# Will this change to a Trainium2 kernel pass its check?

The kernel runs 3 model parts in a row (pythia410, gru, glmedge) on the 8 cores of one Trainium2 chip. It is written with Tile and Bass and kept as a source tree under src/, which a build step joins into one file. The check builds it, runs it in the instruction-level simulator with the race detector on, and compares the outputs with a reference. The source before the change passes.

## The change

~~~diff
--- a/src/common/fold.py
+++ b/src/common/fold.py
@@ -1,9 +1,10 @@
 from src.common.names import ACT, ALU
-def fold(L, w, gain, *after, act=0):
+def fold(L, w, gain, *after, act=0, used=None):
     marks = []
     for lane, js in ((L.dve, range(len(w) - act)), (L.act, range(len(w) - act, len(w)))):
         lane.wait(*after)
         for j in js:
+            lane.wait(used and used[j])
             if lane is L.act:
                 ins = lane.eng.activation(w[j], w[j], ACT.Copy, scale=gain[:, j:j + 1])
             else:
--- a/src/pythia410/prepare.py
+++ b/src/pythia410/prepare.py
@@ -28,9 +28,10 @@
     bank = ring.take(pe)
     pe.wait(k.ready, *m.vec_in[0], *m.wqkv_in, *m.brow_in)
     out = bank.f32(3, P)
-    chain(pe, out, [(m.vecb[:, 8 + j:9 + j].to_broadcast([P, P]), m.wqkv[:, :, j, :]) for j in range(KT)], last=False)
+    used = [pe.mark(chain(pe, out, [(m.vecb[:, 8 + j:9 + j].to_broadcast([P, P]), m.wqkv[:, :, j, :])], first=(j == 0), last=False)) for j in range(KT)]
     a = pe.mark(chain(pe, out, [(k.ones[0:1, :], m.brow[:])], first=False))
-    m.wqkv_ready = fold(L, [m.wqkv[:, :, j, :] for j in range(KT)], m.vec[:, 0:KT], a, ready, act=2)
+    m.wqkv_ready = fold(L, [m.wqkv[:, :, j, :] for j in range(KT)], m.vec[:, 0:KT], ready, act=2, used=used)
+    dve.wait(a)
     m.bqkv_in = dve.mark(dve.eng.tensor_copy(m.bqkv[:].rearrange("p a e -> p (a e)"), bank.f32(384)))
     bank.free = (m.bqkv_in,)
 def up(L, m, ring):
--- a/src/schedule.py
+++ b/src/schedule.py
@@ -26,22 +26,22 @@
 def begin(w):
     L, S, Q, k, p, ring = w.L, w.S, w.Q, w.k, w.p, w.ring
     loads.own_tokens(p, S, w.pi, w.pid)
+    S.lane.wait(p.wqkv_in[2])
     loads.up_weights(p, S, w.pi)
     loads.vectors(p, S, w.pi, 1)
     table(L, p, k)
-    p.warmed = warm(L, ring, 7, p.xin[:, 1, 0:128], p.xin[:, 1, 0:512], *p.x_in[1])
+    p.warmed = warm(L, ring, 5, p.xin[:, 1, 0:128], p.xin[:, 1, 0:512], *p.x_in[1])
     norm(L, p, k, 0)
+    prepare.angles(L, p, k, ring)
     consts.rest(L, k)
     first(L, p, k, ring, 0)
 def prepares(w):
     L, k, p, ring = w.L, w.k, w.p, w.ring
     prepare.qkv(L, p, k, ring)
     yield 0.0
-    prepare.angles(L, p, k, ring)
+    prepare.constants(L, p, k)
     yield 0.0
     prepare.up(L, p, ring)
-    yield 0.0
-    prepare.constants(L, p, k)
     yield 0.0
 def others(w):
     L, k, v, g, e = w.L, w.k, w.v, w.g, w.e
@@ -165,8 +165,8 @@
     e_loads.out_weights(e, S, w.ei, p.xT_done[4])
     yield 0.0
 ORDER = (
-    ("NPNPN FF N TTTP FFW UUUU POL FFFF X LW",
-     "FLO BB F BBBB UU FF BBBBB UUX L BBBBBBBBB",
+    ("NPNPN FF N TTTP FF FFFF UU BB UU O BBBB L X L",
+     "FF L O BBBB UU B FF UUX L BBBBBBBBB",
      "FFFF O F L BB F BBBB UU FF BBBB C B UUC KKLLL BBBBBBBBB",
      "X FFFFFFFF GGGGG F B C B F M BBBBBBBB FF RGGT UU BBBB CO B GGG BBBB R GG BBBBB UUXL",
      "RR FFFFFFFF R GGR B C B K BBBB BBBB BBBB C B K BBBBBBBBB",
~~~

## Review

Nothing has been printed yet beyond the change itself, which touches src/common/fold.py, src/pythia410/prepare.py and src/schedule.py. This opens src/schedule.py from its first line: what do begin, prepares and the generators before the ORDER table do, and in which order are they driven?

~~~text
$ cat -n src/schedule.py | sed -n '1,80p'
1	from src.common import consts
2	from src.common.weave import play
3	from src.glmedge import attend as e_attend
4	from src.glmedge import loads as e_loads
5	from src.glmedge import prepare as e_prepare
6	from src.glmedge import project as e_project
7	from src.glmedge.output import output
8	from src.gru import loads as g_loads
9	from src.gru import mlp as g_mlp
10	from src.gru import prepare as g_prepare
11	from src.gru import steps
12	from src.gru.config import GROUPS
13	from src.pythia410 import attend, loads, prepare
14	from src.pythia410.down import down
15	from src.pythia410.ln import first, norm, norms, send, spread, warm
16	from src.pythia410.qkv import qkv
17	from src.pythia410.total import total
18	from src.pythia410.up import table, up
19	def first_loads(w):
20	    p, S, Q = w.p, w.S, w.Q
21	    loads.vectors(p, S, w.pi, 0)
22	    loads.biases(p, S, w.pi)
23	    loads.angles(p, S, w.pi)
24	    loads.first_tokens(p, Q, w.pi)
25	    loads.qkv_weights(p, Q, w.pi)
26	def begin(w):
27	    L, S, Q, k, p, ring = w.L, w.S, w.Q, w.k, w.p, w.ring
28	    loads.own_tokens(p, S, w.pi, w.pid)
29	    loads.up_weights(p, S, w.pi)
30	    loads.vectors(p, S, w.pi, 1)
31	    table(L, p, k)
32	    p.warmed = warm(L, ring, 7, p.xin[:, 1, 0:128], p.xin[:, 1, 0:512], *p.x_in[1])
33	    norm(L, p, k, 0)
34	    consts.rest(L, k)
35	    first(L, p, k, ring, 0)
36	def prepares(w):
37	    L, k, p, ring = w.L, w.k, w.p, w.ring
38	    prepare.qkv(L, p, k, ring)
39	    yield 0.0
40	    prepare.angles(L, p, k, ring)
41	    yield 0.0
42	    prepare.up(L, p, ring)
43	    yield 0.0
44	    prepare.constants(L, p, k)
45	    yield 0.0
46	def others(w):
47	    L, k, v, g, e = w.L, w.k, w.v, w.g, w.e
48	    g_loads.vectors(v, w.S, w.gi, w.pid)
49	    e_loads.vectors(v, w.S, w.ei)
50	    yield 0.0
51	    e_prepare.tables(L, e)
52	    e_loads.angles(e, w.S, w.ei)
53	    yield 0.0
54	    v.turn(L, w.ring.take(L.pe), k.ident, k.ready)
55	    yield from g_prepare.state(L, g, v, k, w.ring)
56	    yield from e_prepare.rotation(L, e, k)
57	def fronts(w):
58	    L, p, k, ring = w.L, w.p, w.k, w.ring
59	    for c in range(5):
60	        yield from qkv(L, p, k, ring, c)
61	        for t in (2 * c, 2 * c + 1):
62	            yield from attend.peaks(L, p, k, ring, t)
63	def spreads(w):
64	    for c in range(1, 5):
65	        yield from spread(w.L, w.p, c)
66	def ups(w):
67	    for c in range(5):
68	        yield from up(w.L, w.p, w.k, w.ring, c)
69	def tables(w):
70	    table(w.L, w.p, w.k)
71	    yield 0.0
72	def fillers(w):
73	    while True:
74	        warm(w.L, w.ring, 2, w.k.ident[:], w.k.wide[:], w.k.rest)
75	        yield 0.5
76	def backs(w):
77	    L, p, k, ring = w.L, w.p, w.k, w.ring
78	    stages = (attend.shift, attend.weights, attend.mix)
79	    for c in range(5):
80	        ts = (2 * c, 2 * c + 1)
~~~

Lines 36 to 45 show prepares yielding after qkv, angles, up and constants, and lines 34 and 35 show begin calling consts.rest before first. The rest of the file holds the ORDER table and its letters: which generator does each letter stand for, and what does each string drive?

~~~text
$ cat -n src/schedule.py | sed -n '76,155p'
76	def backs(w):
77	    L, p, k, ring = w.L, w.p, w.k, w.ring
78	    stages = (attend.shift, attend.weights, attend.mix)
79	    for c in range(5):
80	        ts = (2 * c, 2 * c + 1)
81	        for f, t in [(f, t) for f in stages for t in ts] if c < 4 else [(f, t) for t in ts for f in stages]:
82	            yield from f(L, p, k, ring, t)
83	        yield from attend.turn_mix(L, p, k, ring, c)
84	        yield from down(L, p, ring, w.X, c)
85	def late_sends(w):
86	    for c in range(1, 5):
87	        send(w.p, w.X, c, w.p.recv_in[0] if c == 4 else None)
88	        yield 0.0
89	def close(w):
90	    for c in range(5):
91	        yield from total(w.L, w.p, w.k, w.ring, w.X, w.Q, c, w.y0d)
92	def gru_steps(w):
93	    for c in range(4):
94	        yield from steps.drive(w.L, w.g, w.k, w.p.xg, w.p.xg_in, c)
95	        for s in (2 * c, 2 * c + 1):
96	            yield from steps.step(w.L, w.g, w.X, s)
97	def gru_rows(w):
98	    L, g, k, ring = w.L, w.g, w.k, w.ring
99	    def project(n):
100	        yield from g_mlp.project(L, g, w.v, ring, w.X, w.p.odd, *GROUPS[n])
101	    def center(n):
102	        yield from g_mlp.center(L, g, k, ring, *GROUPS[n])
103	    def narrow(n):
104	        yield from g_mlp.narrow(L, g, k, ring, w.X, w.Q, w.y1d[n], *GROUPS[n])
105	    def widen(n):
106	        yield from g_mlp.widen(L, g, k, ring, w.X, *GROUPS[n])
107	    yield from project(0)
108	    yield from center(0)
109	    yield from widen(0)
110	    yield from project(1)
111	    yield from narrow(0)
112	    yield from g_mlp.first(L, g, k, ring, w.X, w.e.yg[:])
113	    yield from center(1)
114	    yield from widen(1)
115	    yield from project(2)
116	    yield from center(2)
117	    yield from narrow(1)
118	    yield from widen(2)
119	    yield from project(3)
120	    yield from center(3)
121	    yield from widen(3)
122	    yield from narrow(2)
123	    yield from narrow(3)
124	def glm_keys(w):
125	    for q in range(6):
126	        yield from e_prepare.keys(w.L, w.e, w.k, w.ring, q)
127	def glm(w):
128	    L, e, k, ring = w.L, w.e, w.k, w.ring
129	    yield from e_project.rms(L, e, w.v, k, ring, w.pid, w.g.yg_in)
130	    yield from e_project.project(L, e, ring)
131	    yield from e_project.rotate(L, e, k, ring)
132	    yield from e_attend.scores(L, e, k, ring)
133	    yield from e_attend.soft(L, e, k, ring)
134	    yield from e_attend.mix(L, e, ring, w.X)
135	    yield from output(L, e, k, ring, w.X, w.Q, w.pid, w.y2d)
136	def later_loads(w):
137	    S, p, g, e = w.S, w.p, w.g, w.e
138	    S.longest, S.ahead = 512, 8
139	    S.lane.wait(p.land_in[1])
140	    loads.down_weights(p, S, w.pi)
141	    yield 0.0
142	    g_loads.recurrent(g, S, w.gi, w.pid)
143	    yield 0.0
144	    loads.columns(p, S, w.pi, w.pid)
145	    for q in range(2):
146	        e_loads.keys(e, S, w.ei, q)
147	    yield 0.0
148	    g_loads.mlp(g, S, w.gi)
149	    yield 0.0
150	    S.ahead = 4
151	    S.lane.wait(p.recv_in[0])
152	    e_loads.kv_weights(e, S, w.ei)
153	    yield 0.0
154	    S.ahead = 2
155	    for q in range(2, 6):
~~~

Lines 36 to 45 show prepares yielding after qkv, angles, up and constants, in that order. This opens src/pythia410/prepare.py: which marks do angles, constants, qkv and up wait for, and which marks do they leave for later readers?

~~~text
$ cat -n src/pythia410/prepare.py | sed -n '1,80p'
1	from src.common.fold import fold
2	from src.common.names import ALU, BF16, P
3	from src.common.pe import chain, turn
4	from src.pythia410.config import KT, NT, T
5	def constants(L, m, k):
6	    m.ones_in = L.pool.mark(L.pool.eng.memset(m.va[:, :, :, 64:65], 1.0))
7	    L.act.wait(k.ready)
8	    k.wide_in = L.act.mark(L.act.eng.copy(k.ident32[:], k.ident[:]))
9	    for h in range(2):
10	        ins = L.act.eng.copy(m.qk[64:66, 2 + h, :], k.ident[64:66, 64 + h:65 + h].to_broadcast([2, T]))
11	    m.pick_in = L.act.mark(ins)
12	def angles(L, m, k, ring):
13	    pe, dve = L.pe, L.dve
14	    bank = ring.take(pe)
15	    pe.wait(k.ready, *m.csr_in)
16	    out = bank.bf16(BF16, 16, NT)
17	    for a in range(2):
18	        for n in range(8):
19	            ins = turn(pe, out[:, 8 * a + n, :], m.csr[:, a, n:1024:8], k.ident)
20	    a = pe.mark(ins)
21	    dve.wait(a)
22	    m.cs_in = dve.mark(dve.eng.tensor_copy(m.cs[:].rearrange("p a n t -> p (a n) t"), out))
23	    bank.free = (m.cs_in,)
24	def qkv(L, m, k, ring):
25	    pe, dve = L.pe, L.dve
26	    dve.wait(*m.vec_in[0])
27	    ready = dve.mark(dve.eng.tensor_copy(m.vec[:, 0:16], m.vecb[:, 0:16]))
28	    bank = ring.take(pe)
29	    pe.wait(k.ready, *m.vec_in[0], *m.wqkv_in, *m.brow_in)
30	    out = bank.f32(3, P)
31	    chain(pe, out, [(m.vecb[:, 8 + j:9 + j].to_broadcast([P, P]), m.wqkv[:, :, j, :]) for j in range(KT)], last=False)
32	    a = pe.mark(chain(pe, out, [(k.ones[0:1, :], m.brow[:])], first=False))
33	    m.wqkv_ready = fold(L, [m.wqkv[:, :, j, :] for j in range(KT)], m.vec[:, 0:KT], a, ready, act=2)
34	    m.bqkv_in = dve.mark(dve.eng.tensor_copy(m.bqkv[:].rearrange("p a e -> p (a e)"), bank.f32(384)))
35	    bank.free = (m.bqkv_in,)
36	def up(L, m, ring):
37	    pe, dve = L.pe, L.dve
38	    dve.wait(*m.vec_in[1])
39	    ready = dve.mark(dve.eng.tensor_copy(m.vec[:, 16:38], m.vecb[:, 16:38]))
40	    bank = ring.take(pe)
41	    pe.wait(*m.vec_in[1], *m.wup_in)
42	    out = bank.f32(4)
43	    for h in range(4):
44	        ins = chain(pe, out[:, h:h + 1], [(m.wup[:, j, h:512:4], m.vecb[:, 24 + j:25 + j]) for j in range(KT)])
45	    a = pe.mark(ins)
46	    dve.wait(a, ready)
47	    b = dve.mark(dve.eng.tensor_tensor(m.bup[:], out, m.vec[:, 32:36], op=ALU.add))
48	    dve.eng.tensor_tensor(m.bout[:], m.vec[:, 36:37], m.vec[:, 37:38], op=ALU.add)
49	    bank.free = (b,)
50	    m.wup_ready = fold(L, [m.wup[:, j, :] for j in range(KT)], m.vec[:, 16:16 + KT], a, ready, act=2)
~~~

Lines 7 and 8 of prepare.py show constants copying k.ident into k.ident32 on L.act after k.ready, and line 29 shows qkv waiting for k.ready and three lists of input marks; line 50 shows up calling fold with a. The schedule print stopped at line 155: which letter of ORDER drives which generator?

~~~text
$ cat -n src/schedule.py | sed -n '154,232p'
154	    S.ahead = 2
155	    for q in range(2, 6):
156	        e_loads.keys(e, S, w.ei, q)
157	        yield 0.0
158	        if q == 3:
159	            e_loads.values(e, S, w.ei)
160	            yield 0.0
161	            e_loads.q_weights(e, S, w.ei, 0, *p.xT_in[4], p.xT_done[3])
162	            yield 0.0
163	    e_loads.q_weights(e, S, w.ei, 1)
164	    yield 0.0
165	    e_loads.out_weights(e, S, w.ei, p.xT_done[4])
166	    yield 0.0
167	ORDER = (
168	    ("NPNPN FF N TTTP FFW UUUU POL FFFF X LW",
169	     "FLO BB F BBBB UU FF BBBBB UUX L BBBBBBBBB",
170	     "FFFF O F L BB F BBBB UU FF BBBB C B UUC KKLLL BBBBBBBBB",
171	     "X FFFFFFFF GGGGG F B C B F M BBBBBBBB FF RGGT UU BBBB CO B GGG BBBB R GG BBBBB UUXL",
172	     "RR FFFFFFFF R GGR B C B K BBBB BBBB BBBB C B K BBBBBBBBB",
173	     "GGGGG LLL RR FF C KK FF U R GG UUU"),
174	    ("AC E R FFF R GGG FFF GG RR B FFF E BBBBBB E EE FFF EE R EEE GG BB B E RRR EE R E L E BBBBBB E R",),
175	    ("BB E B E BBBBB R BBBB RR EEE R R CC W",),
176	    ("R",),
177	)
178	def parts(w):
179	    chains = dict(P=prepares(w), N=norms(w.L, w.p, w.k, w.ring), F=fronts(w), U=ups(w), X=spreads(w), B=backs(w), C=close(w), T=late_sends(w), O=others(w), G=gru_steps(w), R=gru_rows(w), W=fillers(w), A=tables(w),
180	                  M=g_prepare.mlp(w.L, w.g, w.v, w.ring), K=glm_keys(w), E=glm(w), L=later_loads(w))
181	    rows = [*w.y0d[0:2]], [*w.y0d[2:4], *w.y1d[0:2]], [w.y0d[4], w.y1d[2], w.y2d], [w.y1d[3]]
182	    begin(w)
183	    for lines, done in zip(ORDER, rows, strict=True):
184	        play(chains, *lines)
185	        yield done
~~~

Lines 31 to 33 of prepare.py show one chain of KT products followed by a bias product, and the change splits that chain with first and marks each piece. Where are chain, fold, mark, wait and take defined in src, on which lines?

~~~text
$ grep -rnE 'def (chain|fold|mark|wait|take|warm|first|norm|table|play|rest|spread|send|norms|turn|basic)\b|^class ' src
src/gru/mlp.py:80:def first(L, m, k, ring, X, yg):
src/gru/plan.py:4:def table():
src/common/arena.py:4:class Arena:
src/common/arena.py:18:    def table(self, prefix, rows, at, life=(0, 9)):
src/common/banks.py:2:class Bank:
src/common/banks.py:28:class Ring:
src/common/banks.py:33:    def take(self, pe):
src/common/stream.py:1:class Stream:
src/common/lanes.py:1:class Lane:
src/common/lanes.py:4:    def mark(self, ins):
src/common/lanes.py:12:    def wait(self, *marks):
src/common/lanes.py:17:class Lanes:
src/common/weave.py:5:def play(chains, *lines):
src/common/consts.py:2:def table():
src/common/consts.py:11:def rest(L, k):
src/common/vectors.py:4:def table():
src/common/vectors.py:6:class Vectors:
src/common/vectors.py:14:    def turn(self, L, bank, ident, ready):
src/common/fold.py:2:def fold(L, w, gain, *after, act=0):
src/common/exchange.py:1:class Channel:
src/common/pe.py:1:def chain(pe, out, pairs, first=True, last=True):
src/common/pe.py:5:def turn(pe, out, in_, ident):
src/common/point.py:5:class ToFirst:
src/common/point.py:10:    def send(self, source, block, src, *after):
src/pythia410/ln.py:5:def norm(L, m, k, j):
src/pythia410/ln.py:25:def first(L, m, k, ring, j):
src/pythia410/ln.py:34:def norms(L, m, k, ring):
src/pythia410/ln.py:43:def warm(L, ring, n, w, x, *after):
src/pythia410/ln.py:50:def send(m, X, c, *after):
src/pythia410/ln.py:52:def spread(L, m, c):
src/pythia410/up.py:4:def table(L, m, k):
src/build.py:43:class Module:
~~~

The ORDER lines 168 to 173 and parts lines 179 to 184 give letters to generators, and the grep lists the definitions in src/common. This opens src/common/lanes.py: does wait accept a value of None or a falsy argument, and what does it issue for a mark?

~~~text
$ cat -n src/common/lanes.py | sed -n '1,50p'
1	class Lane:
2	    def __init__(self, tc, eng, name):
3	        self.eng, self.sem, self.n, self.seen, self.last = eng, tc.alloc_semaphore(f"lane_{name}"), 0, {}, -1
4	    def mark(self, ins):
5	        at = int(ins.ins.name.split("-")[1])
6	        if at <= self.last:
7	            raise ValueError(f"{ins.ins.name} is marked behind I-{self.last}")
8	        self.last = at
9	        ins.then_inc(self.sem, 1)
10	        self.n += 1
11	        return self.sem, self.n
12	    def wait(self, *marks):
13	        for sem, n in filter(None, marks):
14	            if self.seen.get(sem.num, 0) < n:
15	                self.eng.wait_ge(sem, n)
16	                self.seen[sem.num] = n
17	class Lanes:
18	    def __init__(self, tc, name=""):
19	        nc = tc.nc
20	        for k, eng in (("pe", nc.tensor), ("act", nc.scalar), ("dve", nc.vector), ("pool", nc.gpsimd), ("sp", nc.sync)):
21	            setattr(self, k, Lane(tc, eng, name + k))
~~~

The grep placed fold at line 2 of src/common/fold.py, which the change edits. What does each lane of fold wait for before its first product, and what does fold return as marks?

~~~text
$ cat -n src/common/fold.py | sed -n '1,30p'
1	from src.common.names import ACT, ALU
2	def fold(L, w, gain, *after, act=0):
3	    marks = []
4	    for lane, js in ((L.dve, range(len(w) - act)), (L.act, range(len(w) - act, len(w)))):
5	        lane.wait(*after)
6	        for j in js:
7	            if lane is L.act:
8	                ins = lane.eng.activation(w[j], w[j], ACT.Copy, scale=gain[:, j:j + 1])
9	            else:
10	                ins = lane.eng.tensor_scalar(w[j], w[j], gain[:, j:j + 1], None, op0=ALU.mult)
11	        marks += [lane.mark(ins)] if js else []
12	    return marks
~~~

The grep placed norm, first, norms, warm, send and spread in src/pythia410/ln.py. Which engines do these use, what does each wait for, and which marks does warm return?

~~~text
$ cat -n src/pythia410/ln.py | sed -n '1,75p'
1	from src.common.names import ALU, BF16, P
2	from src.common.norms import power
3	from src.common.pe import turn
4	from src.pythia410.config import EPS, KT, D
5	def norm(L, m, k, j):
6	    dve, x = L.dve, m.xin[:, j, :]
7	    e = dve.eng
8	    dve.wait(*m.x_in[j])
9	    e.bn_stats(m.st[:, j, 0, :], x[:, 0:512])
10	    a = dve.mark(e.bn_stats(m.st[:, j, 1, :], x[:, 512:1024]))
11	    dve.wait(a)
12	    a = dve.mark(e.bn_aggr(m.mv[:, j, :], m.st[:, j].rearrange("p a s -> p (a s)")))
13	    dve.wait(a)
14	    dve.wait(power(L, k, m.rs[:, j:j + 1], m.mv[:, j, 1:2], EPS), m.warmed if j == 1 else None)
15	    m.xh_in[j] = dve.mark(e.tensor_scalar(x, x, m.mv[:, j, 0:1], m.rs[:, j:j + 1], op0=ALU.subtract, op1=ALU.mult))
16	def turned(L, m, k, ring, j):
17	    pe, bank = L.pe, ring.take(L.pe)
18	    pe.wait(m.xh_in[j], k.ready)
19	    out = bank.bf16(BF16, KT, P)
20	    for i in range(KT):
21	        ins = turn(pe, out[:, i, :], m.xin[:, j, i:D:KT], k.ident)
22	    m.xh_done[j] = pe.mark(ins)
23	    L.act.wait(m.xh_done[j])
24	    return bank, out
25	def first(L, m, k, ring, j):
26	    bank, out = turned(L, m, k, ring, j)
27	    m.xT_in[0][j] = L.act.mark(L.act.eng.copy(m.xT[0][:, :, j * P:(j + 1) * P], out))
28	    bank.free = (m.xT_in[0][j],)
29	def own(L, m, k, ring):
30	    bank, out = turned(L, m, k, ring, 2)
31	    for i in range(4):
32	        m.xs_in[i + 1] = L.act.mark(L.act.eng.copy(m.xs[:, i], out[:, :, 32 * i:32 * i + 32]))
33	    bank.free = (m.xs_in[4],)
34	def norms(L, m, k, ring):
35	    norm(L, m, k, 1)
36	    yield 0.0
37	    first(L, m, k, ring, 1)
38	    yield 0.5
39	    norm(L, m, k, 2)
40	    yield 0.0
41	    own(L, m, k, ring)
42	    yield 0.5
43	def warm(L, ring, n, w, x, *after):
44	    bank = ring.take(L.pe)
45	    L.pe.wait(*after)
46	    for _ in range(n):
47	        ins = L.pe.eng.matmul(bank.f32(512), w, x, start=True, stop=True)
48	    bank.free = (L.pe.mark(ins),)
49	    return bank.free[0]
50	def send(m, X, c, *after):
51	    m.land_in[c], _ = X.xhat.gather(m.land[:, c % 3], m.xs[:, c - 1], "R p k t -> S p R k t", m.xs_in[c], *after)
52	def spread(L, m, c):
53	    dve = L.dve
54	    dve.wait(m.land_in[c], m.xT_done.get(c - 2))
55	    dst = m.xT[c % 2][:].rearrange("p k (r t) -> p r k t", t=32)
56	    m.xT_in[c] = [dve.mark(dve.eng.tensor_copy(dst, m.land[:, c % 3]))] * 2
57	    yield 0.0
~~~

ORDER now places BB and BBBB before the second O and drops two W. src/pythia410/attend.py holds peaks, shift, weights, mix and turn_mix: how many yields has each, and which tiles, banks and marks does each need at issue?

~~~text
$ cat -n src/pythia410/attend.py | sed -n '1,80p'
1	from src.common.names import ACT, ALU, AX, BF16, FAR, P
2	from src.common.pe import turn
3	from src.pythia410.config import SCALE
4	def peaks(L, m, k, ring, t):
5	    pe, dve, j, ts = L.pe, L.dve, t % 2, slice(t * P, (t + 1) * P)
6	    nk = (t + 1) * P
7	    n_c = -(-nk // 512)
8	    for h in range(2):
9	        for c in range(n_c):
10	            n, out = min(512, nk - c * 512), m.mx[:, j, h, c:c + 1]
11	            bank = ring.take(pe)
12	            s = bank.f32(n)
13	            pe.wait(m.qk_in[t])
14	            a = pe.mark(pe.eng.matmul(s, m.qk[0:64, h, ts], m.qk[0:64, 2 + h, c * 512:c * 512 + n], start=True, stop=True))
15	            dve.wait(a, m.nm_free[j], k.rest)
16	            if c < n_c - 1 and c == 0:
17	                b = dve.mark(dve.eng.tensor_reduce(out, s, axis=AX.X, op=ALU.max, negate=True))
18	            else:
19	                last = c == n_c - 1
20	                first = m.mx[:, j, h, c - 1:c] if c else -FAR
21	                mask = k.wide[:, 512 - n:512] if last else k.wide[:, 0:1].to_broadcast([P, n])
22	                b = dve.mark(dve.eng.tensor_tensor_reduce(s, s, mask, -1.0, first, op0=ALU.add, op1=ALU.min, accum_out=m.nm[:, j, h:h + 1] if last else out))
23	            bank.free = (b,)
24	            if n_c > 1 and c < n_c - 1:
25	                dve.wait(b)
26	            m.nm_in[t] = b
27	            yield 0.03 + n * 0.0005
28	def shift(L, m, k, ring, t):
29	    pe, act, j, ts = L.pe, L.act, t % 2, slice(t * P, (t + 1) * P)
30	    bank = ring.take(pe)
31	    pe.wait(m.nm_in[t])
32	    out = bank.bf16(BF16, P)[64:66, :]
33	    m.nm_free[j] = a = pe.mark(turn(pe, out, m.nm[:, j, :], k.ident))
34	    act.wait(a)
35	    m.nm_in[t] = act.mark(act.eng.copy(m.qk[64:66, 0:2, ts], out.unsqueeze(1).to_broadcast([2, 2, P])))
36	    bank.free = (m.nm_in[t],)
37	    yield 0.07
38	def weights(L, m, k, ring, t):
39	    pe, act, ts = L.pe, L.act, slice(t * P, (t + 1) * P)
40	    for h in range(2):
41	        slot = 2 * (t % 2) + h
42	        for j0 in range(0, t + 1, 4):
43	            jn = min(4, t + 1 - j0)
44	            bank = ring.take(pe)
45	            s = bank.f32(jn, P)
46	            pe.wait(m.nm_in[t], m.pick_in, k.rest)
47	            for j in range(j0, j0 + jn):
48	                ins = pe.eng.matmul(s[:, j - j0, :], m.qk[0:66, 2 + h, j * P:(j + 1) * P], m.qk[0:66, h, ts], start=True, stop=(j != t))
49	                if j == t:
50	                    ins = pe.eng.matmul(s[:, j - j0, :], k.ident[:], k.mask[:], start=False, stop=True)
51	            a = pe.mark(ins)
52	            act.wait(a, m.pT_free[slot], *m.xh_done.values())
53	            m.pT_in[slot] = act.mark(act.eng.activation(m.pT[:, slot, j0:j0 + jn, :], s, ACT.Exp, scale=SCALE))
54	            bank.free = (m.pT_in[slot],)
55	            yield 0.06 * jn
56	def mix(L, m, k, ring, t):
57	    pe, dve, r = L.pe, L.dve, t % 2
58	    bank = ring.take(pe)
59	    o = bank.f32(2, 65)
60	    for h in range(2):
61	        slot = 2 * r + h
62	        pe.wait(m.pT_in[slot], m.v_in[t], m.ones_in)
63	        for j in range(t + 1):
64	            ins = pe.eng.matmul(o[:, h, :], m.pT[:, slot, j, :], m.va[:, j, h, :], start=(j == 0), stop=(j == t))
65	        m.pT_free[slot] = a = pe.mark(ins)
66	        if h == 0:
67	            yield 0.055 * (t + 1)
68	    dve.wait(a)
69	    b = dve.mark(dve.eng.reciprocal(m.rc[:, r, :], o[:, :, 64]))
70	    dve.wait(b, m.mix_free[r])
71	    b = dve.mark(dve.eng.tensor_tensor(m.mix[:, r], o[:, :, 0:64], m.rc[:, r, :].unsqueeze(2).to_broadcast([P, 2, 64]), op=ALU.mult))
72	    bank.free = (b,)
73	    m.mix_in[t] = b
74	    yield 0.055 * (t + 1)
75	def turn_mix(L, m, k, ring, c):
76	    pe, dve = L.pe, L.dve
77	    bank = ring.take(pe)
78	    out = bank.bf16(BF16, 2, P)
79	    for j in range(2):
80	        pe.wait(m.mix_in[2 * c + j])
~~~

Line 84 of schedule.py shows backs driving down after turn_mix, and line 14 imports it from src/pythia410/down.py. How many yields does down have, and which marks of up and of the exchange does it need at issue?

~~~text
$ cat -n src/pythia410/down.py | sed -n '1,50p'
1	from src.common.names import CORES, P
2	from src.common.pe import chain
3	from src.pythia410.config import CH
4	def down(L, m, ring, X, c):
5	    pe, act, r = L.pe, L.act, c % 2
6	    for dd in range(CORES // 2):
7	        bank = ring.take(pe)
8	        s = bank.f32(2, CH)
9	        pe.wait(m.mixT_in[c], m.hid_in[c], *m.wdn_in)
10	        for a in range(2):
11	            cols = slice((2 * dd + a) * P, (2 * dd + a + 1) * P)
12	            ins = chain(pe, s[:, a, :], [(m.wo[:, cols], m.mixT[:, r, :])] + [(m.wdn[:, i, cols], m.hid[:, r, i, :]) for i in range(4)])
13	            if a == 0:
14	                yield 0.62
15	        b = pe.mark(ins)
16	        act.wait(b, m.part_sent, m.cs_in)
17	        m.part_in[c] = act.mark(act.eng.copy(m.part[:, 2 * dd:2 * dd + 2, :], s))
18	        bank.free = (m.part_in[c],)
19	        yield 0.62
20	    m.mixT_free[r] = m.hid_free[r] = b
21	    m.recv_in[c], m.part_sent = X.part.swap(m.recv[:], m.part[:], "R p S t -> S p R t", m.part_in[c], m.xg_in.get(c - 1))
22	    yield 0.0
~~~

Open hazards: the S.lane wait on p.wqkv_in[2], and land slot 1 refilled at c = 4. Which lines in src build Stream, or place tensors at another's address?

~~~text
$ grep -rnE 'Stream\(|Lanes\(|Ring\(|clear|arena\.(place|at|table)|first_loads|life=|consts\.make' src
src/main.py:42:        w.ring, w.g.banks = Ring(banks[0:6]), banks[6:8]
src/main.py:50:    w.L = L = Lanes(tc)
src/main.py:51:    w.S, w.Q = Stream(tc, L.sp, "w", 16), Stream(tc, L.act, "v", 12)
src/main.py:54:    schedule.first_loads(w)
src/main.py:57:    consts.make(L, w.k)
src/gru/plan.py:13:    t, end = arena.table("g", table(), at)
src/schedule.py:19:def first_loads(w):
src/common/arena.py:18:    def table(self, prefix, rows, at, life=(0, 9)):
src/pythia410/plan.py:17:    f, mid = arena.table("p", front(), at, (0, 4))
src/pythia410/plan.py:18:    b, end = arena.table("p", back(), mid, (0, 5))
src/pythia410/plan.py:19:    b["csr"] = arena.place("p_csr", (NT, 2, 1024), BF16, at=arena.at("p_part"), life=(0, 0))
src/pythia410/plan.py:20:    b["xin"] = arena.place("p_xin", (P, 3, D), BF16, at=arena.at("p_pT"), life=(0, 0))
src/glmedge/plan.py:14:    t, end = arena.table("e", early(), at)
src/glmedge/plan.py:15:    u, _ = arena.table("e", [("sT", (P, 2, BG), F32), ("p", (BG, 257), F32), ("pb", (BG, 257), BF16)],
src/glmedge/plan.py:16:                          arena.at("e_kc"), (4, 9))
src/glmedge/plan.py:18:    t["y2b"] = arena.place("e_y2b", (48, 256), BF16, arena.at("p_xs"), (5, 9))
src/glmedge/plan.py:19:    t["y2T"] = arena.place("e_y2T", (P, 2, 48), BF16, arena.at("p_xs") + 512, (5, 9))
src/glmedge/plan.py:20:    t["wq"] = arena.place("e_wq", (P, KT, 512), BF16, arena.at("p_land"), (4, 9))
src/glmedge/plan.py:21:    t["wo"] = arena.place("e_wo", (P, KT, 256), BF16, arena.at("p_wup"), (5, 9))
src/glmedge/prepare.py:7:    m.cs_clear = pool.mark(g.memset(m.csb[:, 1:2], 0.0))
src/glmedge/prepare.py:8:    pool.wait(*a, m.cs_clear)
src/glmedge/loads.py:5:    m.cs_in = [stream.load(m.csb[r:64:2, a:a + 1], i[k].rearrange("o n -> n o"), m.cs_clear)
~~~

The grep gave S on L.sp and Q on L.act at main.py line 51, and showed csr under part and xin under pT. The attend.py print stopped at line 80. How many yields and which dve writes has turn_mix, the last piece of the B count before down?

~~~text
$ cat -n src/pythia410/attend.py | sed -n '75,95p'
75	def turn_mix(L, m, k, ring, c):
76	    pe, dve = L.pe, L.dve
77	    bank = ring.take(pe)
78	    out = bank.bf16(BF16, 2, P)
79	    for j in range(2):
80	        pe.wait(m.mix_in[2 * c + j])
81	        ins = turn(pe, out[:, j, :], m.mix[:, j].rearrange("p h e -> p (h e)"), k.ident)
82	    m.mix_free = [pe.mark(ins)] * 2
83	    dve.wait(m.mix_free[0], m.mixT_free[c % 2])
84	    m.mixT_in[c] = dve.mark(dve.eng.tensor_copy(m.mixT[:, c % 2, :], out.rearrange("p j t -> p (j t)")))
85	    bank.free = (m.mixT_in[c],)
86	    yield 0.13
~~~

turn_mix has one yield and writes mixT on dve. Does the changed kernel then build, run without a race and match the reference?

## Verdict

1. The change marks each of the KT bias products, moves angles into begin, puts constants before up, makes sp wait for p.wqkv_in[2] before up_weights, and reorders the first ORDER pair.
2. Fold: PE's final mark guarded the in-place writes before. Now used[j] marks the product that reads slice j; lanes.py 13 skips None for the other folds. start remains at j = 0, stop on the bias product, and dve waits for a before copying the bank.
3. The sp wait: Q issues wqkv on act in first_loads (main.py 54). S keeps its order of loads.
4. Overlays: csr lies under part, and down.py 16 waits for cs_in. xin lies under pT, and attend.py 52 waits for xh_done after the fourth N.
5. Counts of the pair stay F12, U8, B20, L4, O2, X2, N4, T3; P falls to three, matching prepares. L1 precedes down.
6. Weightiest: land slot 1 refilled at c = 4. X1 still precedes turn_mix on dve, which feeds down and recv_in[0], so the refill stays ordered. No hazard named here is left open.

Forecast: passes.

## The check

~~~text
tile_stack_pythia410_gru_glmedge.py: 40 modules, 1395 lines
Relative error of output 0 in the simulator: 3.566e-03
Relative error of output 1 in the simulator: 4.819e-03
Relative error of output 2 in the simulator: 5.914e-03
1 passed
~~~

## What the pass rests on

The check passed, with relative errors of 3.566e-03, 4.819e-03 and 5.914e-03. The choice under test is the index in the fold wait, because fold writes m.wqkv in place while PE is still multiplying by it. Does a wait for the first product alone, which keeps the order after the wqkv loads, make the race detector speak?

The wait on used[j] in src/common/fold.py holds the in-place write of wqkv slice j until the PE product that reads slice j is done. With used[0] for each slice, dve and act still start after the wqkv loads and the first product, but nothing orders their writes of slices 1 to KT - 1 after the PE reads of those slices. The final wait for a on dve comes after the folds, so it cannot repair this. The run should fail with a data race on wqkv.

~~~diff
--- a/src/common/fold.py
+++ b/src/common/fold.py
@@ -4,7 +4,7 @@
     for lane, js in ((L.dve, range(len(w) - act)), (L.act, range(len(w) - act, len(w)))):
         lane.wait(*after)
         for j in js:
-            lane.wait(used and used[j])
+            lane.wait(used and used[0])
             if lane is L.act:
                 ins = lane.eng.activation(w[j], w[j], ACT.Copy, scale=gain[:, j:j + 1])
             else:
~~~

The build likely succeeds, and the simulator likely stops with a RaceCondition between a PE matmul reading p_wqkv and an in-place dve or act write of the same slice.

~~~text
tile_stack_pythia410_gru_glmedge.py: 40 modules, 1395 lines
E   concourse.bass_interp.WorkerRaceCondition: Worker process crashed during simulation: 1 (exit code 1), 2 (exit code 1), 3 (exit code 1), 4 (exit code 1), 5 (exit code 1), 6 (exit code 1), 7 (exit code 1), 8 (exit code 1)
E   Worker 1 raised bass_rust.RaceCondition: Single-core race (core 0)
E   WRITE(timed_kernel/p_wqkv_107) without proper synchronization with prior op READ(timed_kernel/p_wqkv_107) which is PE instruction #31, but this WRITE is only synchronized with PE instructions through #30.
E   Prior Instruction I-338 :  PE Matmult out=[dt.float32@bank3_set:[[512, 128], [1, 384]]] in=[dt.bfloat16@timed_kernel/p_wqkv_107_set+128:[[3072, 128], [1024, 3], [1, 128]], dt.bfloat16@timed_kernel/p_vecb_113_set+9:[[38, 128], [0, 128]]] start_tensor_calc=False stop_tensor_calc=False tile_size=(128, 128) tile_position=(0, 0)  update:S[lane_pe]++1 layer=timed_kernel
E   Current Instruction I-349 : DVE TensorScalarPtr out=[dt.bfloat16@timed_kernel/p_wqkv_107_set+128:[[3072, 128], [1024, 3], [1, 128]]] in=[dt.bfloat16@timed_kernel/p_wqkv_107_set+128:[[3072, 128], [1024, 3], [1, 128]], dt.float32@timed_kernel/p_vec_114_set+1:[[38, 128], [1, 1]]] op0=AluOpType.mult reverse0=False op1=AluOpType.bypass reverse1=False apply_transpose=False is_tensor_scalar_addr=False is_scalar_tensor_tensor=False is_tensor_tensor_scan=False negate_second_output=False  layer=timed_kernel
E   Prior READ AP: PhysicalAccessPattern(ap=[[3072, 128], [1024, 3], [1, 128]], offset=128, dtype=dt.bfloat16, dynamic_ap_info=None, memref='timed_kernel/p_wqkv_107', memsetref='timed_kernel/p_wqkv_107_set', shape_register=None, bass_ap=None)
E   Current WRITE AP: PhysicalAccessPattern(ap=[[3072, 128], [1024, 3], [1, 128]], offset=128, dtype=dt.bfloat16, dynamic_ap_info=None, memref='timed_kernel/p_wqkv_107', memsetref='timed_kernel/p_wqkv_107_set', shape_register=None, bass_ap=None)
E   Shadow view of prior READ:98
E   Shadow view of current WRITE:98
E   Prior Instruction Traceback:
E     File "test_sim_stack_pythia410_gru_glmedge.py", line 1161, in test_tile_stack_pythia410_gru_glmedge
E       _rtest()
E     File "test_sim_stack_pythia410_gru_glmedge.py", line 867, in test_tile_stack_pythia410_gru_glmedge
E       _ret = tile_stack_pythia410_gru_glmedge_kernel(tc, ins, outs)
E     File "src/main.py:44, in tile_stack_pythia410_gru_glmedge_kernel
E       store(tc, w, schedule__parts(w), tensors)
E     File "src/main.py:65, in store
E       rows = next(parts)
E     File "src/schedule.py:184, in schedule__parts
E       common_weave__play(chains, *lines)
E     File "src/common/weave.py:7, in common_weave__play
E       if next(chains[letter], None) is None:
E     File "src/schedule.py:40, in schedule__prepares
E       pythia410_prepare__qkv(L, p, k, ring)
E     File "src/pythia410/prepare.py:31, in pythia410_prepare__qkv
E       used = [pe.mark(common_pe__chain(pe, out, [(m.vecb[:, 8 + j:9 + j].to_broadcast([common_names__P, common_names__P]), m.wqkv[:, :, j, :])], first=(j == 0), last=False)) for j in range(pythia410_config__KT)]
E     File "src/common/pe.py:3, in common_pe__chain
E       ins = pe.eng.matmul(out, w, x, start=(first and i == 0), stop=(last and i == len(pairs) - 1))
E   Current Instruction Traceback:
E     File "test_sim_stack_pythia410_gru_glmedge.py", line 1161, in test_tile_stack_pythia410_gru_glmedge
E       _rtest()
E     File "test_sim_stack_pythia410_gru_glmedge.py", line 867, in test_tile_stack_pythia410_gru_glmedge
E       _ret = tile_stack_pythia410_gru_glmedge_kernel(tc, ins, outs)
E     File "src/main.py:44, in tile_stack_pythia410_gru_glmedge_kernel
E       store(tc, w, schedule__parts(w), tensors)
E     File "src/main.py:65, in store
E       rows = next(parts)
E     File "src/schedule.py:184, in schedule__parts
E       common_weave__play(chains, *lines)
E     File "src/common/weave.py:7, in common_weave__play
...
E     File "src/common/fold.py:11, in common_fold__fold
E       ins = lane.eng.tensor_scalar(w[j], w[j], gain[:, j:j + 1], None, op0=common_names__ALU.mult)
E   caused by RuntimeError: in instruction I-349: OpDebugInfo(OpDebugInfoData { op_name: None, tensorizer_id: None, filename: Some("tile_stack_pythia410_gru_glmedge.py"), lineno: Some(840), bass_funcname: Some("common_fold__fold"), kernel_name: Some("test_tile_stack_pythia410_gru_glmedge:timed_kernel"), 
E   (The other workers' errors are in this exception's `raised`, and on stderr.)
1 failed
~~~

## Why

In src/common/fold.py each in-place write of m.wqkv slice j on dve or act waits for used[j], the lane_pe mark that src/pythia410/prepare.py sets on the PE product reading that slice; so ordered, the check passed. With used[0] instead, the run ended in a RaceCondition on p_wqkv: the DVE write at offset 128, slice 1, was synchronized with PE through #30, while the product reading it was #31. That report names a DVE write, so act is not isolated; nor are the sp wait, the moved angles and constants, or the new ORDER.

In these runs the in-place fold of wqkv held where each slice's write waited for a PE mark at or after the product reading that slice, and failed where the first product's mark stood in for those of the later slices.

Read before the verdict: src/schedule.py:1-80, src/schedule.py:76-155, src/pythia410/prepare.py:1-80, src/schedule.py:154-232, src/common/lanes.py:1-50, src/common/fold.py:1-30, src/pythia410/ln.py:1-75, src/pythia410/attend.py:1-80, src/pythia410/down.py:1-50, src/pythia410/attend.py:75-95.
